# Will this change to a Trainium2 kernel pass its check?

The kernel runs 3 model parts in a row (gte, moonl, ernie) on the 8 cores of one Trainium2 chip. It is written with Tile and Bass and kept as a source tree under src/, which a build step joins into one file. The check builds it, runs it in the instruction-level simulator with the race detector on, and compares the outputs with a reference. The source before the change passes.

## The change

~~~diff
--- a/src/common/sems.py
+++ b/src/common/sems.py
@@ -6,10 +6,10 @@
     "sm", "rd", "dg", "st", "p", "pv", "ls", "nm",
     "nz", "ns", "nc", "nq", "ng", "nl", "nr", "nt", "no",
     "mtd", "op", "gt", "up", "ga", "hd", "dn", "pt", "su",
-    "ro", "mt8", "mtp", "mtc", "lt", "la", "lx", "lz", "ltt", "rk", "rq", "qx", "lp", "kn", "ke", "qo_d", "qo_a", "ko", "rx", "y1", "y3",
+    "ro", "mt8", "mtp", "mtc", "lt", "la", "lx", "lz", "ltt", "rk", "rq", "qx", "lp", "kn", "ke", "qo_d", "qo_a", "ko", "rx", "y1", "fp", "fs",
     "kp", "kev_a", "kev_d", "eq", "er", "erp", "es", "em", "emp", "ew", "ev", "en", "eo", "er2", "er3", "ex", "eg", "eh", "ed", "ef", "ey",
     "rwp", "rw",
-    "hi", "xa", "xx1", "xp1_1", "xp1_2", "xp1_3", "l0", "xk", "xl", "xn", "xr", "xm", "xx2", "xp2_1", "xp2_2", "xp2_3", "l1", "xy", "xo", "xh", "x2A", "xf", "sent",
+    "hi", "xa", "xx1", "xp1_1", "xp1_2", "xp1_3", "l0", "xk", "xl", "xn", "xr", "xm", "xx2", "xp2_1", "xp2_2", "xp2_3", "l1", "xe", "xy", "xo", "xh", "x2A", "xf", "sent",
     "s_mix", "s_x1", "s_part", "s_lat", "s_mmix", "s_h2", "s_mpart", "s_y",
     "done0", "done1", "done2",
 )
--- a/src/ernie/plan.py
+++ b/src/ernie/plan.py
@@ -10,7 +10,7 @@
 MLP = stack(W2, W3, ("ewo", (P, 8, 1024), BF), ("ewu", (P, 8, 384), BF))
 PARTNER = stack(moonl.BASE, moonl.ACT["x2"][0], ("x6", (P, 2, 8, 3), BF), ("xoR", (P, 8, 3), F32))
 ACTS = stack(
-    moonl.ACT["x2"][0], moonl.ACT["mact"][0],
+    KEYS["ewg"][0] + 6 * KB, W1,
     ("esq", (P, 2, 8, 3), BF), ("exg", (P, 2, 8, 3), F32), ("ers", (P, 6), F32), ("eh6", (P, 2, 8, 3), BF), ("qk", (P, 10, 6), F32), ("et", (P, 9, 6), F32), ("eq6", (P, 9, 6), BF),
     ("m1", (P, 48), F32), ("m2", (P, 48), F32), ("m3", (48, 1), F32), ("dg", (48, 48), BF), ("pT", (P, 11, 48), BF), ("pn", (P, 48), F32), ("pvn", (P, 48), F32), ("tot", (P, 48), F32),
     ("emix", (P, 48), BF), ("xoS", (P, 8, 3), F32), ("ex2", (P, 8, 3), F32), ("esq2", (P, 8, 3), BF), ("exg2", (P, 8, 3), F32), ("ers2", (P, 3), F32), ("eh2", (P, 8, 3), BF), ("h2A", (P, 8, 24), BF),
--- a/src/ernie/qkv.py
+++ b/src/ernie/qkv.py
@@ -5,7 +5,7 @@
 from src.common.stream import landed
 def act(k):
     act, e, s = k.nc.scalar, k.e, k.s
-    act.wait_ge(s.y3, 1)
+    act.wait_ge(s.fs, 4)
     act.wait_ge(s.xy, GOT)
     act.activation(e.esq[:], e.x6[:], ACT.Square).then_inc(s.nq, 1)
     act.wait_ge(s.ns, 7)
@@ -29,7 +29,7 @@
     pe.matmul(k.bank.f32(2, 54), k.c.swap_f[:], e.qk[:, 0:9].rearrange("p j n -> p (j n)"), start=True, stop=True).then_inc(s.erp, 1)
 def dve(k):
     dve, e, s = k.nc.vector, k.e, k.s
-    dve.wait_ge(s.y3, 1)
+    dve.wait_ge(s.fs, 4)
     dve.wait_ge(s.xy, GOT)
     dve.tensor_tensor(e.exg[:], e.x6[:], spread(cast(col(k, "ernie_g_a"), 3), 1, 2), op=ALU.mult).then_inc(s.ng, 1)
     dve.wait_ge(s.ng, 5)
--- /dev/null
+++ b/src/moonl/first.py
@@ -0,0 +1,36 @@
+from src.common import exchange
+from src.common.exchange import GOT
+from src.common.isa import ALU
+from src.moonl.config import CFG
+def out(k):
+    return k.bank.f32(0, 96).rearrange("p (m s n) -> p s m n", m=8, s=4)
+def pe(k):
+    pe, m, s = k.nc.tensor, k.m, k.s
+    pe.wait_ge(s.hd, 10)
+    for t in range(8):
+        for f, (_, n) in enumerate(CFG.TILES):
+            hid = m.mhid[:n, f].rearrange("p (s n) -> p s n", s=4)[:, :, 0:3]
+            last = pe.matmul(k.bank.f32(0, 96)[:, 12 * t : 12 * t + 12].rearrange("p (s n) -> p s n", s=4), m.mwd[:n, f, t * 128 : (t + 1) * 128], hid,
+                             start=f == 0, stop=f == len(CFG.TILES) - 1)
+    last.then_inc(s.fp, 1)
+def act(k):
+    act, m, s = k.nc.scalar, k.m, k.s
+    act.wait_ge(s.fp, 1)
+    act.copy(m.fpart[:], out(k)[:, 1:4]).then_inc(s.fp, 1)
+def dve(k):
+    dve, m, s = k.nc.vector, k.m, k.s
+    dve.wait_ge(s.fp, 2)
+    dve.tensor_tensor(m.fsum[:], out(k)[:, 0], m.x2[:, :, 0:3], op=ALU.add).then_inc(s.fs, 1)
+    dve.wait_ge(s.xe, 3 * GOT)
+    for j in range(3):
+        dve.wait_ge(s.fs, j + 1)
+        dve.tensor_tensor(k.e.x6[:, 0] if j == 2 else m.fsum[:], m.fsum[:], m.frecv[:, j], op=ALU.add).then_inc(s.fs, 1)
+def pool(k):
+    pool, m, s = k.nc.gpsimd, k.m, k.s
+    pool.wait_ge(s.fp, 2)
+    for x in range(1, 4):
+        exchange.to_die(k, m.frecv[:, x - 1], m.fpart[:, x - 1], x, s.xe, s.sent)
+def pool_on(k):
+    k.nc.gpsimd.wait_ge(k.s.fs, 4)
+    exchange.to_partner(k, k.e.x6[:, 1], k.e.x6[:, 0], k.s.xy, k.s.s_y)
+
--- a/src/moonl/mlp.py
+++ b/src/moonl/mlp.py
@@ -2,6 +2,7 @@
 from src.common.exchange import GOT
 from src.common.isa import ALU
 from src.common.stream import landed
+from src.moonl import first
 from src.moonl.config import CFG
 def pe(k):
     pe, m, s = k.nc.tensor, k.m, k.s
@@ -11,6 +12,7 @@
     pe.wait_ge(s.xx2, 3 * GOT)
     for g in range(4):
         mlp.up_pe(k, CFG, m.h2[:], m.mwg, m.mwu, g, 6)
+    first.pe(k)
     for slot in (1, 2, 3, 0):
         mlp.down_pe(k, CFG, m.mhid, m.mwd, slot, 6)
 def act(k):
@@ -19,22 +21,24 @@
     for g in range(4):
         mlp.up_act(k, CFG, m.mact, g, 6)
     act.preload_act_table_set(norms.TABLES)
+    first.act(k)
     mlp.parts_act(k, CFG, m.mpart, 4, 3)
 def dve(k):
     dve, m, s = k.nc.vector, k.m, k.s
-    x6 = k.e.x6
     for g in range(4):
         mlp.up_dve(k, CFG, m.mact, m.mhid, g, 6)
+    first.dve(k)
+def finish_dve(k):
+    dve, m, s = k.nc.vector, k.m, k.s
     mlp.sum_dve(k, m.x2[:].rearrange("p t n -> p (t n)"), m.mrecv, m.mu[:], (s.xp2_1, s.xp2_2, s.xp2_3), 3)
     dve.wait_ge(s.dn, 8)
-    first = lambda ap: ap.rearrange("p (t n) -> p t n", t=8)[:, :, 0:3]
-    dve.tensor_tensor(x6[:, 0], first(k.bank.f32(4, 512)), first(m.mu[:]), op=ALU.add).then_inc(s.y3, 1)
     dve.tensor_tensor(m.y1T[:].rearrange("p t n -> p (t n)"), k.bank.f32(4, 512), m.mu[:], op=ALU.add).then_inc(s.y1, 1)
 def pool(k):
     s = k.s
+    first.pool(k)
     for x, arrived in ((1, s.xp2_1), (2, s.xp2_2), (3, s.xp2_3)):
         k.nc.gpsimd.wait_ge(s.pt, 3 + x)
         exchange.to_die(k, k.m.mrecv[:, x - 1], k.m.mpart[:, x - 1], x, arrived, s.s_mpart)
-    k.nc.gpsimd.wait_ge(k.s.y3, 1)
-    exchange.to_partner(k, k.e.x6[:, 1], k.e.x6[:, 0], k.s.xy, k.s.s_y)
+        if x == 1:
+            first.pool_on(k)
 
--- a/src/moonl/plan.py
+++ b/src/moonl/plan.py
@@ -15,10 +15,10 @@
 ACT = stack(
     BASE, ACTS_END,
     ("mixR", (64, 8, 128), BF), ("x2", (P, 8, 64), F32), ("xg2", (P, 8, 64), F32), ("rs2", (P, 64), F32), ("h2", (P, 4, 8, 64), BF),
-    ("mact", (P, 2, 512), F32), ("mhid", (P, 6, 256), BF), ("mpart", (P, 3, 512), BF), ("mrecv", (P, 3, 512), BF), ("y1T", (P, 8, 64), BF),
+    ("mact", (P, 2, 512), F32), ("mhid", (P, 6, 256), BF), ("mpart", (P, 3, 512), BF), ("mrecv", (P, 3, 512), BF), ("fpart", (P, 3, 8, 3), F32), ("frecv", (P, 3, 8, 3), F32), ("fsum", (P, 8, 3), F32), ("y1T", (P, 8, 64), BF),
 )
 LATE = {**stack(ACT["xg2"][0], ACT["rs2"][0], ("mu", (P, 512), F32)), **stack(ACT["mact"][0], ACT["mhid"][0], ("mrows", (64, 1024), BF)),
-        **stack(ACT["mpart"][0], ACT["mrecv"][0], ("sq2", (P, 8, 64), BF)), **stack(ACT["mrecv"][0], ACT["y1T"][0], ("mixT", (P, 8, 64), BF))}
+        **stack(ACT["mpart"][0], ACT["mrecv"][0], ("sq2", (P, 8, 64), BF)), **stack(ACT["mrecv"][0], ACT["fpart"][0], ("mixT", (P, 8, 64), BF))}
 ACT_END = ACT["y1T"][0] + 1024
 PLAN = {**KEEP, **MLP, **OUT, **IN, **ATT, **ACT, **LATE}
 
--- a/src/schedule.py
+++ b/src/schedule.py
@@ -76,7 +76,7 @@
     m_rows.pool(k)
     e_oproj.pool(k)
     e_mlp.pool(k)
-    for sem, sends in ((s.s_mpart, 3), (s.s_y, 1), (s.sent, 7)):
+    for sem, sends in ((s.s_mpart, 3), (s.s_y, 1), (s.sent, 10)):
         nc.gpsimd.wait_ge(sem, sends * SENT)
 def pe(k):
     k.pid_pe = k.nc.tensor.partition_id()
@@ -141,6 +141,7 @@
     m_oproj.dve(k)
     m_mlp.dve(k)
     e_qkv.dve(k)
+    m_mlp.finish_dve(k)
     e_attn.dve(k)
     m_rows.dve(k)
     e_oproj.dve(k)
~~~

## Review

The diff moves the first MoonL columns into a new early path and adds semaphores fp, fs and xe. src/schedule.py, which the diff changes, is read from line 25. In which order does the tensor engine run the stages around m_mlp, e_qkv and e_attn?

~~~text
$ cat -n src/schedule.py | sed -n '25,104p'
25	from src.moonl import oproj as m_oproj
26	from src.moonl import plan as m_plan
27	from src.moonl import proj as m_proj
28	from src.moonl import reorder as m_reorder
29	from src.moonl import rows as m_rows
30	def loads(k):
31	    s, gate = k.s, stream.gate
32	    values = e_loads.values(k)
33	    items = g_loads.own(k) + g_loads.up_w(k) + g_loads.down_w(k) + m_loads.queries(k)
34	    items += [gate(s.s_mix, 2 * SENT)] + m_loads.latent(k)
35	    items += [gate(s.s_x1, 3 * SENT)] + m_loads.out_w(k) + m_loads.gate_up_w(k)
36	    items += [gate(s.s_part, 3 * SENT)] + [gate(s.dn, 4)] + e_loads.keys(k)
37	    items += [gate(s.s_lat, 4 * SENT)] + m_loads.down_w(k) + e_loads.small(k) + e_loads.gate_w(k)
38	    items += [gate(s.s_mmix, SENT)] + values
39	    items += [gate(s.s_h2, 3 * SENT)] + e_loads.queries(k)
40	    items += [gate(s.s_mpart, 3 * SENT), gate(s.s_y, SENT)] + e_loads.out_w(k) + e_loads.up_w(k)
41	    return items
42	def sp(k):
43	    nc, s = k.nc, k.s
44	    first = g_loads.inputs(k) + g_loads.out_w(k) + g_loads.gate_w(k)
45	    stream.issue(k, first, window=sems.RING)
46	    k.pid = nc.sync.partition_id()
47	    rest = loads(k)
48	    k.at = stream.places(first + rest)
49	    stream.issue(k, rest, len(first))
50	    for arrived, n, done in ((s.l0, 2, s.done0), (s.l1, 4, s.done1)):
51	        nc.sync.wait_ge(s.rw, n)
52	        nc.sync.wait_ge(arrived, FIRST_GOT)
53	        nc.sync.nop().then_inc(done, 1)
54	def pool(k):
55	    nc, s = k.nc, k.s
56	    consts.pool(k)
57	    g_qkv.pool_zeros(k)
58	    g_turn.pool(k)
59	    g_qkv.pool(k)
60	    exchange.hello(k)
61	    consts.pool_loads(k)
62	    attention.pool(k, k.ga)
63	    g_attn.pool(k)
64	    g_oproj.pool(k)
65	    m_reorder.pool(k)
66	    g_mlp.pool(k)
67	    m_inp.pool(k)
68	    m_proj.pool(k)
69	    m_lift.pool(k)
70	    g_rows.pool(k)
71	    attention.pool(k, k.ma)
72	    e_mlp.clear(k)
73	    m_attn.pool(k)
74	    m_oproj.pool(k)
75	    m_mlp.pool(k)
76	    m_rows.pool(k)
77	    e_oproj.pool(k)
78	    e_mlp.pool(k)
79	    for sem, sends in ((s.s_mpart, 3), (s.s_y, 1), (s.sent, 7)):
80	        nc.gpsimd.wait_ge(sem, sends * SENT)
81	def pe(k):
82	    k.pid_pe = k.nc.tensor.partition_id()
83	    k.nc.tensor.wait_ge(k.s.ones, 1)
84	    warm.keep(k, 6, 7)
85	    g_turn.pe(k)
86	    g_qkv.pe(k)
87	    g_attn.pe(k, k.ga)
88	    g_turn.pe_own(k)
89	    params.pe(k)
90	    g_oproj.pe(k)
91	    g_mlp.pe(k)
92	    m_inp.pe(k)
93	    m_proj.pe(k)
94	    g_rows.pe(k)
95	    e_keys.pe(k)
96	    m_lift.pe(k)
97	    m_attn.pe(k, k.ma)
98	    m_oproj.pe(k)
99	    m_mlp.pe(k)
100	    e_qkv.pe(k)
101	    e_attn.pe(k)
102	    m_rows.pe(k)
103	    e_oproj.pe(k)
104	    e_mlp.pe(k)
~~~

The schedule shows m_mlp, e_qkv, e_attn, m_rows on the tensor engine (lines 99 to 102); the diff's schedule hunk puts finish_dve between e_qkv.dve and e_attn.dve on the vector engine. The diff edits src/ernie/qkv.py. Which banks and semaphores does each engine use there?

~~~text
$ cat -n src/ernie/qkv.py | sed -n '1,75p'
1	from src.common.consts import col
2	from src.common.exchange import GOT
3	from src.common.isa import ACT, ALU, cast, spread
4	from src.common.norms import act_rstd
5	from src.common.stream import landed
6	def act(k):
7	    act, e, s = k.nc.scalar, k.e, k.s
8	    act.wait_ge(s.y3, 1)
9	    act.wait_ge(s.xy, GOT)
10	    act.activation(e.esq[:], e.x6[:], ACT.Square).then_inc(s.nq, 1)
11	    act.wait_ge(s.ns, 7)
12	    act_rstd(k, k.bank.f32(0, 6), 1024, k.c.eps[:, 1:2], 4, e.ers[:])
13	def pe(k):
14	    pe, e, s = k.nc.tensor, k.e, k.s
15	    pe.wait_ge(s.nq, 5)
16	    for t in range(8):
17	        last = pe.matmul(k.bank.f32(0, 6).rearrange("p (s n) -> p s n", s=2), k.c.ones[:], e.esq[:, :, t, :], start=t == 0, stop=t == 7)
18	    last.then_inc(s.ns, 1)
19	    for name in ("ewk", "ewv", "ewq"):
20	        landed(k, pe, name)
21	    pe.wait_ge(s.no, 6)
22	    ps = k.bank.f32(1, 60).rearrange("p (j s n) -> p j s n", j=10, s=2)
23	    for j in range(10):
24	        w, first = ((e.ewq, 128 * j), (e.ewk, 0), (e.ewv, 0))[max(0, j - 7)]
25	        for t in range(8):
26	            last = pe.matmul(ps[:, j], w[:, t, first : first + 128], e.eh6[:, :, t, :], start=t == 0, stop=t == 7)
27	    last.then_inc(s.eq, 1)
28	    pe.wait_ge(s.er, 1)
29	    pe.matmul(k.bank.f32(2, 54), k.c.swap_f[:], e.qk[:, 0:9].rearrange("p j n -> p (j n)"), start=True, stop=True).then_inc(s.erp, 1)
30	def dve(k):
31	    dve, e, s = k.nc.vector, k.e, k.s
32	    dve.wait_ge(s.y3, 1)
33	    dve.wait_ge(s.xy, GOT)
34	    dve.tensor_tensor(e.exg[:], e.x6[:], spread(cast(col(k, "ernie_g_a"), 3), 1, 2), op=ALU.mult).then_inc(s.ng, 1)
35	    dve.wait_ge(s.ng, 5)
36	    dve.wait_ge(s.nr, 5)
37	    dve.tensor_tensor(e.eh6[:], e.exg[:], spread(e.ers[:].rearrange("p (s n) -> p s n", s=2), 2, 8), op=ALU.mult).then_inc(s.no, 1)
38	    dve.wait_ge(s.eq, 1)
39	    dve.tensor_copy(e.qk[:].rearrange("p j n -> p (j n)"), k.bank.f32(1, 60)).then_inc(s.er, 1)
40	    dve.wait_ge(s.er, 1)
41	    dve.tensor_scalar(e.et[:], e.qk[:, 0:9], k.c.ecs[:, 0:1], None, op0=ALU.mult).then_inc(s.er, 1)
42	    dve.wait_ge(s.er, 2)
43	    dve.wait_ge(s.erp, 1)
44	    dve.scalar_tensor_tensor(e.eq6[:].rearrange("p j n -> p (j n)"), k.bank.f32(2, 54), k.c.ecs[:, 1:2], e.et[:].rearrange("p j n -> p (j n)"), op0=ALU.mult, op1=ALU.add).then_inc(s.er, 1)
~~~

The vector engine in src/ernie/qkv.py waits on y3, xy, ng, nr, eq, er, erp (lines 32 to 43), and PSUM banks 0, 1 and 2 are used at lines 12, 17, 22, 29. The mlp hunks call mlp.up_pe, down_pe, parts_act and sum_dve. Where are these defined, and which increments and waits of hd, pt and dn exist across src/?

~~~text
$ grep -rnE 'def (up|down|parts|sum)_[a-z]+|s\.(hd|pt|dn|y1|gt|up)\b' src
src/gte/mlp.py:37:    dve.wait_ge(s.dn, 4)
src/gte/mlp.py:43:        k.nc.gpsimd.wait_ge(s.pt, x)
src/gte/loads.py:21:def up_w(k):
src/gte/loads.py:23:def down_w(k):
src/ernie/loads.py:21:def up_w(k):
src/moonl/mlp.py:29:    dve.wait_ge(s.dn, 8)
src/moonl/mlp.py:32:    dve.tensor_tensor(m.y1T[:].rearrange("p t n -> p (t n)"), k.bank.f32(4, 512), m.mu[:], op=ALU.add).then_inc(s.y1, 1)
src/moonl/mlp.py:36:        k.nc.gpsimd.wait_ge(s.pt, 3 + x)
src/moonl/rows.py:4:    pe.wait_ge(s.y1, 1)
src/moonl/loads.py:18:def down_w(k):
src/schedule.py:36:    items += [gate(s.s_part, 3 * SENT)] + [gate(s.dn, 4)] + e_loads.keys(k)
src/common/mlp.py:8:def up_pe(k, cfg, xp, wg, wu, g, g0):
src/common/mlp.py:11:        pe.wait_ge(s.hd, g0 + g - 1)
src/common/mlp.py:12:    for w, b, sem in ((wg, g % 2, s.gt), (wu, 2 + g % 2, s.up)):
src/common/mlp.py:19:def up_act(k, cfg, buf, g, g0):
src/common/mlp.py:22:    act.wait_ge(s.gt, g0 + g + 1)
src/common/mlp.py:24:        act.wait_ge(s.hd, g0 + g - 1)
src/common/mlp.py:26:def up_dve(k, cfg, buf, hid, g, g0):
src/common/mlp.py:29:    dve.wait_ge(s.up, g0 + g + 1)
src/common/mlp.py:32:    dve.tensor_tensor(out, buf[: src.shape[0], g % 2, : src.shape[1]], src, op=ALU.mult).then_inc(s.hd, 1)
src/common/mlp.py:33:def down_pe(k, cfg, hid, wd, slot, g0):
src/common/mlp.py:38:            pe.wait_ge(s.hd, g0 + g + 1)
src/common/mlp.py:44:    last.then_inc(s.dn, 1)
src/common/mlp.py:45:def parts_act(k, cfg, part, d0, p0):
src/common/mlp.py:48:        act.wait_ge(s.dn, d0 + x)
src/common/mlp.py:49:        act.copy(part[:, x - 1], k.bank.f32(4 + x, cfg.KT * cfg.TOK)).then_inc(s.pt, 1)
src/common/mlp.py:50:def sum_dve(k, x, recv, u, arrived, u0):
~~~

The diff moves the ACTS stack of src/ernie/plan.py from MoonL's x2 to 6 KB past the start of the KEYS tile ewg. What lies at that offset, and which tiles are stacked there?

~~~text
$ cat -n src/ernie/plan.py | sed -n '1,50p'
1	from src.common.arena import END, KB, W0, W1, W2, W3, stack
2	from src.common.isa import BF, F32, P
3	from src.moonl import plan as moonl
4	LATER = moonl.KEEP["latA"][0]
5	KEEP = {**stack(LATER, LATER + 2 * KB, ("h2R", (24, 1024), BF)), **stack(LATER + 2 * KB, LATER + 5 * KB, ("parts", (P, 8, 192), BF)), **stack(LATER + 5 * KB, LATER + 6 * KB, ("x2A", (P, 8, 24), F32))}
6	KEYS = stack(W0, W1, ("kc", (P, 6, 11, 128), BF), ("ewg", (P, 8, 384), BF))
7	CACHE = stack(W3, W3 + 34 * KB, ("kT", (P, 66, 128), BF), ("vc", (P, 6, 11, 128), BF))
8	PROJ = stack(W3 + 34 * KB, END, ("ewq", (P, 8, 1024), BF))
9	SMALL = stack(W2 + 22 * KB + 512, W3, ("ewk", (P, 8, 128), BF), ("ewv", (P, 8, 128), BF), ("ewd", (P, 3, 1024), BF))
10	MLP = stack(W2, W3, ("ewo", (P, 8, 1024), BF), ("ewu", (P, 8, 384), BF))
11	PARTNER = stack(moonl.BASE, moonl.ACT["x2"][0], ("x6", (P, 2, 8, 3), BF), ("xoR", (P, 8, 3), F32))
12	ACTS = stack(
13	    moonl.ACT["x2"][0], moonl.ACT["mact"][0],
14	    ("esq", (P, 2, 8, 3), BF), ("exg", (P, 2, 8, 3), F32), ("ers", (P, 6), F32), ("eh6", (P, 2, 8, 3), BF), ("qk", (P, 10, 6), F32), ("et", (P, 9, 6), F32), ("eq6", (P, 9, 6), BF),
15	    ("m1", (P, 48), F32), ("m2", (P, 48), F32), ("m3", (48, 1), F32), ("dg", (48, 48), BF), ("pT", (P, 11, 48), BF), ("pn", (P, 48), F32), ("pvn", (P, 48), F32), ("tot", (P, 48), F32),
16	    ("emix", (P, 48), BF), ("xoS", (P, 8, 3), F32), ("ex2", (P, 8, 3), F32), ("esq2", (P, 8, 3), BF), ("exg2", (P, 8, 3), F32), ("ers2", (P, 3), F32), ("eh2", (P, 8, 3), BF), ("h2A", (P, 8, 24), BF),
17	    ("eact", (P, 72), F32), ("ehid", (P, 3, 24), BF), ("epart", (P, 192), BF), ("yT", (P, 8, 24), BF),
18	)
19	ROWS = {**stack(moonl.ACT["mhid"][0], moonl.ACT["mpart"][0], ("erows", (24, 1024), BF)), **stack(moonl.ACT["mact"][0] + 2 * KB, moonl.ACT["mhid"][0], ("hrow", (3, 1024), BF))}
20	PLAN = {**KEEP, **KEYS, **CACHE, **PROJ, **SMALL, **MLP, **PARTNER, **ACTS, **ROWS}
~~~

The helpers are in src/common/mlp.py from line 8 on. In src/ernie/plan.py ewg ends the KEYS stack in W0 to W1, so ACTS would begin at the end of its 6 KB. Hazards: other tiles in the rest of W0, shared PSUM banks, skipped waits, in-order blocking. Which MoonL tiles lie there?

~~~text
$ cat -n src/moonl/plan.py | sed -n '1,30p'
1	from src.common.arena import ACTS, ACTS_END, END, KB, LAND, LAND_END, W1, W2, W3, stack
2	from src.common.isa import BF, F32, P
3	KEEP = stack(LAND + 16 * KB, LAND_END, ("land1", (64, 8, 1024), BF), ("latA", (P, 8, 2, 64), BF), ("krA", (96, 8, 64), BF), ("qA", (96, 8, 128), BF))
4	MLP = {**stack(W1, W2, ("mwd", (P, 6, 1024), BF)), **stack(W2, W3, ("mwg", (P, 8, 704), BF), ("mwu", (P, 8, 704), BF))}
5	OUT = stack(W3 + 34 * KB, END, ("mwo", (P, 8, 1024), BF))
6	IN = stack(W3, W3 + 34 * KB, ("wq9", (P, 9, 12, 128), BF), ("wkv", (P, 8, 288), BF), ("lift", (P, 2, 2, 128), BF), ("tab", (64, 2, 16), BF), ("tab8", (64, 2, 8, 16), BF))
7	BASE = ACTS + 1920 + 960 + 1536
8	ATT = stack(
9	    BASE, ACTS_END,
10	    ("msq", (P, 6, 64), BF), ("mxg", (P, 8, 64), F32), ("mrs", (P, 64), F32), ("h", (P, 8, 64), BF), ("csT", (P, 2, 64), BF), ("qn", (P, 8, 64), BF), ("qr", (P, 2, 2, 64), BF),
11	    ("mt", (P, 4, 2, 64), F32), ("kt", (64, 4, 16), F32), ("ss", (64, 1), F32), ("junk", (64, 256), BF), ("lat", (64, 256), BF), ("kr", (64, 32), BF), ("latT", (P, 2, 64), BF),
12	    ("krT", (96, 64), BF), ("latP", (P, 2, 512), BF), ("mq", (P, 2, 512), BF), ("mk", (P, 2, 512), BF), ("mv", (P, 4, 2, 65), BF), ("mpT", (P, 2, 4, 512), BF),
13	    ("mdiag", (P, 8, 128), BF), ("mmx", (P, 8), F32), ("mrc", (P, 2, 4), F32), ("mix", (P, 4, 128), BF),
14	)
15	ACT = stack(
16	    BASE, ACTS_END,
17	    ("mixR", (64, 8, 128), BF), ("x2", (P, 8, 64), F32), ("xg2", (P, 8, 64), F32), ("rs2", (P, 64), F32), ("h2", (P, 4, 8, 64), BF),
18	    ("mact", (P, 2, 512), F32), ("mhid", (P, 6, 256), BF), ("mpart", (P, 3, 512), BF), ("mrecv", (P, 3, 512), BF), ("y1T", (P, 8, 64), BF),
19	)
20	LATE = {**stack(ACT["xg2"][0], ACT["rs2"][0], ("mu", (P, 512), F32)), **stack(ACT["mact"][0], ACT["mhid"][0], ("mrows", (64, 1024), BF)),
21	        **stack(ACT["mpart"][0], ACT["mrecv"][0], ("sq2", (P, 8, 64), BF)), **stack(ACT["mrecv"][0], ACT["y1T"][0], ("mixT", (P, 8, 64), BF))}
22	ACT_END = ACT["y1T"][0] + 1024
23	PLAN = {**KEEP, **MLP, **OUT, **IN, **ATT, **ACT, **LATE}
~~~

The grep pointed to src/common/mlp.py lines 8 to 50 for the MLP helpers. Which banks do the up, down, part and sum stages use, and which waits stand before the writes of banks 0 to 3?

~~~text
$ cat -n src/common/mlp.py | sed -n '1,65p'
1	from src.common.isa import ALU
2	SLOTS = 4
3	def bank(k, cfg, b, g, j):
4	    n = SLOTS * cfg.TOK
5	    return k.bank.f32(b, n, rows=(0, cfg.TILES[cfg.GROUPS[g][0]][1]), at=j * n)
6	def whole(k, cfg, b, g):
7	    return k.bank.f32(b, len(cfg.GROUPS[g]) * SLOTS * cfg.TOK, rows=(0, cfg.TILES[cfg.GROUPS[g][0]][1]))
8	def up_pe(k, cfg, xp, wg, wu, g, g0):
9	    pe, s = k.nc.tensor, k.s
10	    if g >= 2:
11	        pe.wait_ge(s.hd, g0 + g - 1)
12	    for w, b, sem in ((wg, g % 2, s.gt), (wu, 2 + g % 2, s.up)):
13	        for j, f in enumerate(cfg.GROUPS[g]):
14	            first, n = cfg.TILES[f]
15	            out = bank(k, cfg, b, g, j).rearrange("p (s n) -> p s n", s=SLOTS)
16	            for t in range(cfg.KT):
17	                last = pe.matmul(out, w[:, t, first : first + n], xp[:, :, t, :], start=t == 0, stop=t == cfg.KT - 1)
18	        last.then_inc(sem, 1)
19	def up_act(k, cfg, buf, g, g0):
20	    act, s = k.nc.scalar, k.s
21	    src = whole(k, cfg, g % 2, g)
22	    act.wait_ge(s.gt, g0 + g + 1)
23	    if g >= 2:
24	        act.wait_ge(s.hd, g0 + g - 1)
25	    act.activation(buf[: src.shape[0], g % 2, : src.shape[1]], src, cfg.FUNC).then_inc(s.ga, 1)
26	def up_dve(k, cfg, buf, hid, g, g0):
27	    dve, s = k.nc.vector, k.s
28	    src, tiles = whole(k, cfg, 2 + g % 2, g), cfg.GROUPS[g]
29	    dve.wait_ge(s.up, g0 + g + 1)
30	    dve.wait_ge(s.ga, g0 + g + 1)
31	    out = hid[: src.shape[0], tiles[0] : tiles[-1] + 1, :].rearrange("p m n -> p (m n)")
32	    dve.tensor_tensor(out, buf[: src.shape[0], g % 2, : src.shape[1]], src, op=ALU.mult).then_inc(s.hd, 1)
33	def down_pe(k, cfg, hid, wd, slot, g0):
34	    pe, s = k.nc.tensor, k.s
35	    ps = k.bank.f32(4 + slot, cfg.KT * cfg.TOK)
36	    for g, tiles in enumerate(cfg.GROUPS):
37	        if slot == 1:
38	            pe.wait_ge(s.hd, g0 + g + 1)
39	        for f in tiles:
40	            n = cfg.TILES[f][1]
41	            for m in range(cfg.KT):
42	                last = pe.matmul(ps[:, m * cfg.TOK : (m + 1) * cfg.TOK], wd[:n, f, m * 128 : (m + 1) * 128], hid[:n, f, slot * cfg.TOK : (slot + 1) * cfg.TOK],
43	                                 start=f == 0 and m == 0, stop=f == len(cfg.TILES) - 1 and m == cfg.KT - 1)
44	    last.then_inc(s.dn, 1)
45	def parts_act(k, cfg, part, d0, p0):
46	    act, s = k.nc.scalar, k.s
47	    for x in range(1, SLOTS):
48	        act.wait_ge(s.dn, d0 + x)
49	        act.copy(part[:, x - 1], k.bank.f32(4 + x, cfg.KT * cfg.TOK)).then_inc(s.pt, 1)
50	def sum_dve(k, x, recv, u, arrived, u0):
51	    dve, s = k.nc.vector, k.s
52	    for j in range(SLOTS - 1):
53	        dve.wait_ge(arrived[j], 16)
54	        if j:
55	            dve.wait_ge(s.su, u0 + j)
56	        dve.tensor_tensor(u, u if j else x, recv[:, j], op=ALU.add).then_inc(s.su, 1)
57	    dve.wait_ge(s.su, u0 + SLOTS - 1)
~~~

Region bounds W0, W1, W2, W3, END and stack come from src.common.arena, per line 1 of src/ernie/plan.py. Which values do they have, and which plan stacks across src/ use W0, W1, ACTS_END or BASE?

~~~text
$ grep -rnE '\bW[0-3]\b|\bEND\b|ACTS_END|\bBASE\b|ACT_END|def stack' src
src/gte/plan.py:1:from src.common.arena import ACTS, ACTS_END, KB, LAND, W0, W1, W2, W3, stack
src/gte/plan.py:4:MLP = stack(W0, W1, ("wg", (P, 6, 768), BF), ("wu", (P, 6, 768), BF), ("wd", (P, 6, 768), BF))
src/gte/plan.py:5:WO = stack(W1, W2, ("woA", (P, 4, 768), BF), ("woB", (P, 2, 768), BF))
src/gte/plan.py:7:    W2, W3,
src/gte/plan.py:12:    ACTS, ACTS_END,
src/gte/plan.py:16:OWN = stack(ACTS_END - 3 * KB, ACTS_END, ("xo", (80, 768), BF), ("xoT", (P, 6, 80), BF))
src/gte/plan.py:18:    ACTS + 1920, ACTS_END - 3 * KB,
src/ernie/plan.py:1:from src.common.arena import END, KB, W0, W1, W2, W3, stack
src/ernie/plan.py:6:KEYS = stack(W0, W1, ("kc", (P, 6, 11, 128), BF), ("ewg", (P, 8, 384), BF))
src/ernie/plan.py:7:CACHE = stack(W3, W3 + 34 * KB, ("kT", (P, 66, 128), BF), ("vc", (P, 6, 11, 128), BF))
src/ernie/plan.py:8:PROJ = stack(W3 + 34 * KB, END, ("ewq", (P, 8, 1024), BF))
src/ernie/plan.py:9:SMALL = stack(W2 + 22 * KB + 512, W3, ("ewk", (P, 8, 128), BF), ("ewv", (P, 8, 128), BF), ("ewd", (P, 3, 1024), BF))
src/ernie/plan.py:10:MLP = stack(W2, W3, ("ewo", (P, 8, 1024), BF), ("ewu", (P, 8, 384), BF))
src/ernie/plan.py:11:PARTNER = stack(moonl.BASE, moonl.ACT["x2"][0], ("x6", (P, 2, 8, 3), BF), ("xoR", (P, 8, 3), F32))
src/moonl/plan.py:1:from src.common.arena import ACTS, ACTS_END, END, KB, LAND, LAND_END, W1, W2, W3, stack
src/moonl/plan.py:4:MLP = {**stack(W1, W2, ("mwd", (P, 6, 1024), BF)), **stack(W2, W3, ("mwg", (P, 8, 704), BF), ("mwu", (P, 8, 704), BF))}
src/moonl/plan.py:5:OUT = stack(W3 + 34 * KB, END, ("mwo", (P, 8, 1024), BF))
src/moonl/plan.py:6:IN = stack(W3, W3 + 34 * KB, ("wq9", (P, 9, 12, 128), BF), ("wkv", (P, 8, 288), BF), ("lift", (P, 2, 2, 128), BF), ("tab", (64, 2, 16), BF), ("tab8", (64, 2, 8, 16), BF))
src/moonl/plan.py:7:BASE = ACTS + 1920 + 960 + 1536
src/moonl/plan.py:9:    BASE, ACTS_END,
src/moonl/plan.py:16:    BASE, ACTS_END,
src/moonl/plan.py:22:ACT_END = ACT["y1T"][0] + 1024
src/common/arena.py:6:ACTS, ACTS_END = 58 * KB, 97 * KB
src/common/arena.py:7:W0, W1, W2, W3, END = 97 * KB, 125 * KB, 137 * KB, 171 * KB, 223 * KB + 512
src/common/arena.py:11:def stack(start, end, *items):
~~~

Bounds from src/common/arena.py: W0 97 KB, W1 125 KB; kc takes 16896 bytes and ewg 6144, so ACTS gets 119.5 to 125 KB, in GTE's W0 weights and no MoonL tile of src/moonl/plan.py. The diff puts finish_dve between e_qkv.dve and e_attn.dve in order. What does src/ernie/attn.py wait on and which counts and banks does it use?

~~~text
$ cat -n src/ernie/attn.py | sed -n '1,60p'
1	from src.common.isa import ACT, ALU, AX, spread
2	from src.common.stream import landed
3	from src.ernie.config import COLS, NK, SCALE, SEQ, SPLIT
4	PARTS = ((3, 0, SPLIT), (4, SPLIT, NK - SPLIT))
5	def bank(k, part):
6	    b, _, n = PARTS[part]
7	    return k.bank.f32(b, COLS * n).rearrange("p (t c) -> p t c", c=COLS)
8	def pe(k):
9	    pe, e, s = k.nc.tensor, k.e, k.s
10	    pe.wait_ge(s.er, 3)
11	    pe.wait_ge(s.kev_d, 9)
12	    pe.wait_ge(s.kev_a, 8)
13	    new = k.bank.f32(5, COLS)
14	    for j in range(SEQ):
15	        q = e.eq6[:, 0:8, j]
16	        pe.matmul(new[:, 8 * j : 8 * j + 8], e.eq6[:, 8, j : j + 1].to_broadcast([128, 128]), q, start=j == 0, stop=j == SEQ - 1)
17	    for part, (_, first, n) in enumerate(PARTS):
18	        for t in range(n):
19	            for j in range(SEQ):
20	                last = pe.matmul(bank(k, part)[:, t, 8 * j : 8 * j + 8], e.kT[:, 11 * j + first + t, :], e.eq6[:, 0:8, j], start=t == 0 and j == 0, stop=t == n - 1 and j == SEQ - 1)
21	        last.then_inc(s.es, 1)
22	    pe.wait_ge(s.em, 4)
23	    pe.transpose(k.bank.f32(6, 128, rows=(0, COLS)), e.m1[:], k.c.id_f[:]).then_inc(s.emp, 1)
24	    pe.wait_ge(s.em, 6)
25	    for part, (_, _, n) in enumerate(PARTS):
26	        pe.matmul(bank(k, part), k.c.ones[:COLS, :], spread(e.dg[:], 1, n), start=False, stop=True, skip_group_check=True).then_inc(s.emp, 1)
27	    pe.matmul(new, k.c.ones[:COLS, :], e.dg[:], start=False, stop=True, skip_group_check=True).then_inc(s.emp, 1)
28	    landed(k, pe, "vc")
29	    pe.wait_ge(s.ew, 2)
30	    for t in range(NK):
31	        last = pe.matmul(k.bank.f32(0, COLS), k.c.ones[:], e.pT[:, t, :], start=t == 0, stop=t == NK - 1)
32	    last.then_inc(s.ev, 1)
33	    for j in range(SEQ):
34	        for t in range(NK):
35	            last = pe.matmul(k.bank.f32(1, COLS)[:, 8 * j : 8 * j + 8], e.vc[:, j, t, :], e.pT[:, t, 8 * j : 8 * j + 8], start=t == 0, stop=t == NK - 1)
36	    last.then_inc(s.ev, 1)
37	def act(k):
38	    act, e, s = k.nc.scalar, k.e, k.s
39	    for part, (_, first, n) in enumerate(PARTS):
40	        act.wait_ge(s.emp, 2 + part)
41	        act.activation(e.pT[:, first : first + n, :], bank(k, part), ACT.Exp, scale=SCALE).then_inc(s.ew, 1)
42	    act.wait_ge(s.emp, 4)
43	    act.activation(e.pn[:], k.bank.f32(5, COLS), ACT.Exp, scale=SCALE).then_inc(s.ew, 1)
44	def dve(k):
45	    dve, e, s = k.nc.vector, k.e, k.s
46	    for part, dst in enumerate((e.m1, e.m2)):
47	        dve.wait_ge(s.es, part + 1)
48	        dve.tensor_reduce(dst[:], bank(k, part).rearrange("p t c -> p c t"), axis=AX.X, op=ALU.max).then_inc(s.em, 1)
49	    dve.wait_ge(s.em, 1)
50	    dve.tensor_tensor(e.m1[:], e.m1[:], k.bank.f32(5, COLS), op=ALU.max).then_inc(s.em, 1)
51	    dve.wait_ge(s.em, 3)
52	    dve.tensor_tensor(e.m1[:], e.m1[:], e.m2[:], op=ALU.max).then_inc(s.em, 1)
53	    dve.wait_ge(s.emp, 1)
54	    dve.tensor_reduce(e.m3[:], k.bank.f32(6, 128, rows=(0, COLS)), axis=AX.X, op=ALU.max).then_inc(s.em, 1)
55	    dve.wait_ge(s.em, 5)
56	    dve.tensor_scalar(e.dg[:], k.c.id[:COLS, :COLS], e.m3[:], -1.0, op0=ALU.mult, op1=ALU.mult).then_inc(s.em, 1)
57	    groups = lambda ap: ap.rearrange("p (j g) -> p j g", g=8)
58	    dve.wait_ge(s.ew, 3)
59	    dve.tensor_tensor(groups(e.pvn[:]), groups(e.pn[:]), spread(e.qk[:, 9, :], 2, 8), op=ALU.mult).then_inc(s.en, 1)
60	    dve.wait_ge(s.ev, 1)
~~~

The diff's first.pool and first.pool_on call exchange.to_die and exchange.to_partner with semaphores sent, xe, xy and s_y. Which addresses, semaphores and queue does each call use?

~~~text
$ cat -n src/common/exchange.py | sed -n '1,75p'
1	from concourse.replica_groups import PhysicalAddress, get_dma_mask_from_physical, get_hbm_peer, logical_to_physical_core_id
2	ARMS = 128
3	SENT = 16
4	FIRST_BITS = {1: 16, 2: 16, 3: 16, 4: 8, 5: 8, 6: 8, 7: 8}
5	FIRST_GOT = sum(FIRST_BITS.values())
6	GOT = 16
7	def to_all(k, dst, src, arrived, sent, kind, pattern, **sizes):
8	    k.nc.gpsimd.remote_dma_broadcast_einops(dst, src, remote_sem=arrived, local_sem=sent, sizes=sizes or None, **{kind: pattern})
9	def hello(k):
10	    k.nc.gpsimd.wait_ge(k.s.ones, 2)
11	    to_all(k, k.c.hello[:], k.c.zero[0:16, 0:16], k.s.hi, k.s.sent, "repeat", "R p f -> S p R f")
12	def to_partner(k, dst, src, arrived, sent):
13	    for arm in k.nc.gpsimd.switch_core_id(n=ARMS):
14	        peer = get_hbm_peer(arm.pa)
15	        k.nc.gpsimd.remote_dma(dst, src, remote_sem=arrived, local_sem=sent, pid=peer.peer_pid, routing_id=peer.peer_routing_id,
16	                               dma_engine_mask=peer.peer_dma_mask)
17	def to_die(k, dst, src, x, arrived, sent):
18	    for arm in k.nc.gpsimd.switch_core_id(n=ARMS):
19	        peer = PhysicalAddress.from_phys(logical_to_physical_core_id(arm.logical ^ x))
20	        mask = get_dma_mask_from_physical(arm.pa.phys, peer.phys)
21	        assert mask == 0xFFFF, (arm.logical, x, mask)
22	        k.nc.gpsimd.remote_dma(dst, src, remote_sem=arrived, local_sem=sent, pid=peer.pnc, routing_id=peer.rid, dma_engine_mask=mask)
23	def route_to_first(arm):
24	    first = PhysicalAddress.from_phys(logical_to_physical_core_id(arm.logical - arm.logical % 8))
25	    return first, get_dma_mask_from_physical(arm.pa.phys, first.phys)
26	def to_first(k, slots, src, arrived):
27	    for arm in k.nc.gpsimd.switch_core_id(n=ARMS):
28	        r = arm.logical % 8
29	        if r:
30	            first, mask = route_to_first(arm)
31	            assert mask.bit_count() == FIRST_BITS[r], (arm.logical, mask)
32	            k.nc.gpsimd.remote_dma(slots[r], src, remote_sem=arrived, local_sem=k.s.sent, pid=first.pnc, routing_id=first.rid, dma_engine_mask=mask)
33	            k.nc.gpsimd.sem_inc(arrived, FIRST_GOT)
34	        if r == 0 or FIRST_BITS[r] < SENT:
35	            k.nc.gpsimd.sem_inc(k.s.sent, SENT - FIRST_BITS.get(r, 0))
~~~

The diff raises the final wait on sent from 7 to 10, and first.pe needs mwd landed. Which other lines wait on or pass sent, xy, su, no, nr, y3 or x6, so that new counts or moved orders could meet them?

~~~text
$ grep -rnE 's\.sent\b|\(s\.su\b|s\.y3|s\.xy|landed\(k, [a-z]+, .(mwd|mwg)|x6\b|wait_ge\(s\.(ng|nr|no|nq|ns), |clear|ALIGN|mixR|u0' src
src/gte/mlp.py:13:    pe.wait_ge(s.no, 1)
src/gte/mlp.py:15:    pe.wait_ge(s.nr, 1)
src/gte/mlp.py:35:    dve.wait_ge(s.no, 2)
src/gte/rows.py:4:    pe.wait_ge(s.no, 3)
src/gte/oproj.py:53:    k.nc.gpsimd.wait_ge(s.no, 1)
src/ernie/mlp.py:37:def clear(k):
src/ernie/plan.py:11:PARTNER = stack(moonl.BASE, moonl.ACT["x2"][0], ("x6", (P, 2, 8, 3), BF), ("xoR", (P, 8, 3), F32))
src/ernie/qkv.py:8:    act.wait_ge(s.y3, 1)
src/ernie/qkv.py:9:    act.wait_ge(s.xy, GOT)
src/ernie/qkv.py:10:    act.activation(e.esq[:], e.x6[:], ACT.Square).then_inc(s.nq, 1)
src/ernie/qkv.py:11:    act.wait_ge(s.ns, 7)
src/ernie/qkv.py:15:    pe.wait_ge(s.nq, 5)
src/ernie/qkv.py:21:    pe.wait_ge(s.no, 6)
src/ernie/qkv.py:32:    dve.wait_ge(s.y3, 1)
src/ernie/qkv.py:33:    dve.wait_ge(s.xy, GOT)
src/ernie/qkv.py:34:    dve.tensor_tensor(e.exg[:], e.x6[:], spread(cast(col(k, "ernie_g_a"), 3), 1, 2), op=ALU.mult).then_inc(s.ng, 1)
src/ernie/qkv.py:35:    dve.wait_ge(s.ng, 5)
src/ernie/qkv.py:36:    dve.wait_ge(s.nr, 5)
src/ernie/oproj.py:17:    pe.wait_ge(s.nq, 6)
src/ernie/oproj.py:21:    pe.wait_ge(s.no, 7)
src/ernie/oproj.py:33:    act.wait_ge(s.ns, 8)
src/ernie/oproj.py:39:    dve.tensor_tensor(e.ex2[:], out(k)[:, :, 0:3], e.x6[:, 0], op=ALU.add).then_inc(s.ex, 1)
src/ernie/oproj.py:46:    dve.wait_ge(s.ng, 6)
src/ernie/oproj.py:47:    dve.wait_ge(s.nr, 6)
src/ernie/oproj.py:57:    exchange.to_partner(k, e.xoR[:], e.xoS[:], s.xo, s.sent)
src/ernie/oproj.py:59:    exchange.to_all(k, e.h2R[:], e.hrow[:], s.xh, s.sent, "repeat", "R i n -> S (R i) n")
src/moonl/proj.py:10:    pe.wait_ge(s.no, 4)
src/moonl/mlp.py:10:    pe.wait_ge(s.no, 5)
src/moonl/mlp.py:25:    x6 = k.e.x6
src/moonl/mlp.py:31:    dve.tensor_tensor(x6[:, 0], first(k.bank.f32(4, 512)), first(m.mu[:]), op=ALU.add).then_inc(s.y3, 1)
src/moonl/mlp.py:38:    k.nc.gpsimd.wait_ge(k.s.y3, 1)
src/moonl/mlp.py:39:    exchange.to_partner(k, k.e.x6[:, 1], k.e.x6[:, 0], k.s.xy, k.s.s_y)
src/moonl/attn.py:48:    exchange.to_all(k, m.mixR[:], m.mix[:], k.s.xm, k.s.s_mmix, "rearrange", "R (S i) b n -> S (b i) R n", i=16)
src/moonl/plan.py:17:    ("mixR", (64, 8, 128), BF), ("x2", (P, 8, 64), F32), ("xg2", (P, 8, 64), F32), ("rs2", (P, 64), F32), ("h2", (P, 4, 8, 64), BF),
src/moonl/inp.py:25:    dve.wait_ge(s.no, 3)
src/moonl/oproj.py:18:        last = pe.transpose(k.bank.bf(6, 512)[:, 64 * r : 64 * r + 64], m.mixR[:, r, :], k.c.id[:64, :64])
src/schedule.py:72:    e_mlp.clear(k)
src/schedule.py:79:    for sem, sends in ((s.s_mpart, 3), (s.s_y, 1), (s.sent, 7)):
src/common/mlp.py:50:def sum_dve(k, x, recv, u, arrived, u0):
src/common/mlp.py:55:            dve.wait_ge(s.su, u0 + j)
(54 lines in all)
~~~

The earlier lines show src/ernie/attn.py line 10 waiting er 3, which src/ernie/qkv.py line 44 meets before finish_dve reads bank 4, while attn.py PARTS puts part 1 in bank 4. The other two waits are kev_d 9 and kev_a 8. Which lines increment or pass kev_d and kev_a, and do any belong to finish_dve's later work?

~~~text
$ grep -rnE 'kev_|s\.er\b|bank\.(f32|bf)\(4|s\.mwd|"mwd"|xx2' src
src/gte/turn.py:29:        last = pe.transpose(k.bank.bf(4, 2, at=2 * part), k.c.b_rows[:, 128 * part : 128 * part + 128], k.c.id[:2, :2])
src/gte/turn.py:63:    nc.vector.tensor_copy(c.qkb[:], k.bank.bf(4, 4)).then_inc(s.par, 1)
src/gte/mlp.py:38:    norms.ln_dve_sum(k, 1, tiles(k.bank.f32(4, 480)), tiles(g.u[:]), g.zb[:], g.z[:])
src/gte/attn.py:18:        return k.bank.f32(4 + (5 * h + i) % 2, 320)
src/ernie/mlp.py:27:    act.activation(e.eact[:], k.bank.f32(4, 72), ACT.Silu).then_inc(s.eh, 1)
src/ernie/attn.py:10:    pe.wait_ge(s.er, 3)
src/ernie/attn.py:11:    pe.wait_ge(s.kev_d, 9)
src/ernie/attn.py:12:    pe.wait_ge(s.kev_a, 8)
src/ernie/qkv.py:28:    pe.wait_ge(s.er, 1)
src/ernie/qkv.py:39:    dve.tensor_copy(e.qk[:].rearrange("p j n -> p (j n)"), k.bank.f32(1, 60)).then_inc(s.er, 1)
src/ernie/qkv.py:40:    dve.wait_ge(s.er, 1)
src/ernie/qkv.py:41:    dve.tensor_scalar(e.et[:], e.qk[:, 0:9], k.c.ecs[:, 0:1], None, op0=ALU.mult).then_inc(s.er, 1)
src/ernie/qkv.py:42:    dve.wait_ge(s.er, 2)
src/ernie/qkv.py:44:    dve.scalar_tensor_tensor(e.eq6[:].rearrange("p j n -> p (j n)"), k.bank.f32(2, 54), k.c.ecs[:, 1:2], e.et[:].rearrange("p j n -> p (j n)"), op0=ALU.mult, op1=ALU.add).then_inc(s.er, 1)
src/ernie/oproj.py:23:        last = pe.transpose(k.bank.bf(4, 1024, rows=(0, 3))[:, t * 128 : t * 128 + 128], e.eh2[:, t, :], k.c.id[:])
src/ernie/oproj.py:50:    dve.tensor_copy(e.hrow[:], k.bank.bf(4, 1024, rows=(0, 3))).then_inc(s.er3, 1)
src/ernie/keys.py:4:    return k.bank.f32(4 + g % 4, 128 * len(GROUPS[g]))
src/ernie/keys.py:13:            pe.wait_ge(s.kev_a if g % 2 else s.kev_d, g // 2 - 1)
src/ernie/keys.py:23:    take(k, k.nc.scalar, k.nc.scalar.copy, k.s.kev_a, 1)
src/ernie/keys.py:25:    take(k, k.nc.vector, k.nc.vector.tensor_copy, k.s.kev_d, 0)
src/moonl/proj.py:53:    pk = k.bank.f32(4, 32, rows=(0, 64))
src/moonl/mlp.py:8:    for name in ("mwg", "mwu", "mwd"):
src/moonl/mlp.py:11:    pe.wait_ge(s.xx2, 3 * GOT)
src/moonl/mlp.py:31:    dve.tensor_tensor(x6[:, 0], first(k.bank.f32(4, 512)), first(m.mu[:]), op=ALU.add).then_inc(s.y3, 1)
src/moonl/mlp.py:32:    dve.tensor_tensor(m.y1T[:].rearrange("p t n -> p (t n)"), k.bank.f32(4, 512), m.mu[:], op=ALU.add).then_inc(s.y1, 1)
src/moonl/attn.py:10:        return k.bank.f32(4 + b % 2, 512 - 128 * b)
src/moonl/plan.py:4:MLP = {**stack(W1, W2, ("mwd", (P, 6, 1024), BF)), **stack(W2, W3, ("mwg", (P, 8, 704), BF), ("mwu", (P, 8, 704), BF))}
src/moonl/loads.py:20:    return pieces("mwd", m.mwd[:, 0:5], src[0:640, :].rearrange("(t p) n -> p t n", p=128), 2) + [load("mwd", m.mwd[0:64, 5], src[640:704, :])]
src/moonl/oproj.py:46:        exchange.to_die(k, k.m.h2[:, x], k.m.h2[:, 0], x, k.s.xx2, k.s.s_h2)
src/common/mlp.py:35:    ps = k.bank.f32(4 + slot, cfg.KT * cfg.TOK)
src/common/mlp.py:49:        act.copy(part[:, x - 1], k.bank.f32(4 + x, cfg.KT * cfg.TOK)).then_inc(s.pt, 1)
src/common/sems.py:10:    "kp", "kev_a", "kev_d", "eq", "er", "erp", "es", "em", "emp", "ew", "ev", "en", "eo", "er2", "er3", "ex", "eg", "eh", "ed", "ef", "ey",
src/common/sems.py:12:    "hi", "xa", "xx1", "xp1_1", "xp1_2", "xp1_3", "l0", "xk", "xl", "xn", "xr", "xm", "xx2", "xp2_1", "xp2_2", "xp2_3", "l1", "xy", "xo", "xh", "x2A", "xf", "sent",
~~~

The lines read so far do not show the scalar and vector engine lists of src/schedule.py beyond line 104. Where do the stages that raise kev_d and kev_a stand against m_mlp.dve, e_qkv.dve and the new finish_dve on the vector engine?

~~~text
$ cat -n src/schedule.py | sed -n '105,165p'
105	    e_mlp.finish_pe(k)
106	def act(k):
107	    consts.act_loads(k)
108	    k.nc.scalar.preload_act_table_set("natural_log_exp_and_others")
109	    g_turn.act(k)
110	    g_qkv.act(k)
111	    attention.act(k, k.ga)
112	    g_turn.act_own(k)
113	    g_oproj.act(k)
114	    g_mlp.act(k)
115	    m_inp.act(k)
116	    m_proj.act(k)
117	    e_keys.act(k)
118	    m_lift.act(k)
119	    attention.act(k, k.ma)
120	    m_oproj.act(k)
121	    m_mlp.act(k)
122	    e_qkv.act(k)
123	    e_attn.act(k)
124	    e_oproj.act(k)
125	    e_mlp.act(k)
126	    e_mlp.finish_act(k)
127	def dve(k):
128	    k.pid_dve = k.nc.vector.partition_id()
129	    g_turn.dve(k)
130	    g_qkv.dve(k)
131	    attention.dve(k, k.ga)
132	    params.dve(k)
133	    g_oproj.dve(k)
134	    g_mlp.dve(k)
135	    m_inp.dve(k)
136	    m_proj.dve(k)
137	    g_rows.dve(k)
138	    e_keys.dve(k)
139	    m_lift.dve(k)
140	    attention.dve(k, k.ma)
141	    m_oproj.dve(k)
142	    m_mlp.dve(k)
143	    e_qkv.dve(k)
144	    e_attn.dve(k)
145	    m_rows.dve(k)
146	    e_oproj.dve(k)
147	    e_mlp.dve(k)
148	    e_mlp.finish_dve(k)
149	def run(tc, ins, outs):
150	    nc = tc.nc
151	    k = SimpleNamespace(tc=tc, nc=nc, ins=ins, outs=outs, s=sems.make(tc), bank=arena.Banks(nc), tables=consts.tables(nc))
152	    k.c, k.g, k.m, k.e = (arena.place(nc, p) for p in (consts.PLAN, g_plan.PLAN, m_plan.PLAN, e_plan.PLAN))
153	    s = k.s
154	    k.ga, k.ma = g_attn.describe(k), m_attn.describe(k)
155	    placed = [t[:] for part in (k.c, k.g, k.m, k.e) for t in vars(part).values()] + [k.bank.all[:]]
156	    rows = {s.done0: k.g.land0[:], s.done1: k.m.land1[:]}
157	    done = {(sem, 1): [t] for sem, t in rows.items()} | {(s.done2, 2): [t for t in placed if all(t.tensor.name != r.tensor.name for r in rows.values())]}
158	    with tc.tile_critical(name="layers", done=done):
159	        for program in (sp, pool, pe, act, dve):
160	            program(k)
161	    out = outs[0][:, :].rearrange("(j r) d -> j r d", r=8)
162	    with tc.If(k.pid == 0):
163	        nc.sync.dma_start(out[16:80], k.g.land0[0:64])
164	        nc.sync.dma_start(out[0:16], k.g.land0[64:80])
165	        nc.sync.dma_start(outs[1][:, :].rearrange("(i r) d -> i r d", r=8), k.m.land1[:])
~~~

kev_a and kev_d are raised by src/ernie/keys.py lines 23 and 25, in e_keys.act and e_keys.dve, which stand at src/schedule.py lines 117 and 138, before m_mlp.act and m_mlp.dve, so neither wait covers finish_dve. Does the check report the resulting unordered read and write of PSUM bank 4?

## Verdict

1. The change computes x6 early from bank 0 and moves the read of bank 4 for y1T into finish_dve, behind e_qkv.dve.
2. Before, src/moonl/mlp.py line 32 read bank 4 ahead of e_qkv.dve on the vector engine. er 3 (src/ernie/qkv.py line 44) followed that read, and src/ernie/attn.py line 10 waits er 3.
3. Now er 3 is raised before finish_dve. PE passes line 10; kev_d 9 and kev_a 8 come from e_keys, much earlier (src/schedule.py lines 117 and 138). PARTS gives part 1 bank 4, so attn.py line 20 writes it while finish_dve may still wait for xp2 and read it. Nothing read orders the two. This hazard should fire.
4. Bank 0: hd 10 follows the group 2 reads; first.dve reads it before fs 4, and qkv.py line 15 waits nq 5, raised behind fs 4. This hazard is closed.
5. ACTS: 119.5 to 125 KB lies behind ewg (16896 plus 6144 bytes from 97 KB); the plans show only GTE weights there otherwise. The exact end of use was not read, likely safe.
6. Blocking: first.pool sends wait only fp 2, so fs 4 needs no later send of the same queue; finish_dve needs no e_attn result. No cycle was seen.
7. Open: remote frecv and x6 writes over attention tiles and mixR, only partly read; the landed wait for mwd stands in the loop of src/moonl/mlp.py line 8. These weigh less than step 3.

Forecast: data race.

## The check

~~~text
tile_stack_gte_moonl_ernie.py: 44 modules, 1752 lines
E   concourse.bass_interp.WorkerRaceCondition: Worker process crashed during simulation: 1 (exit code 1), 2 (exit code 1), 3 (exit code 1), 6 (exit code 1)
E   Worker 1 raised bass_rust.PsumBankConflict: PSUM bank conflict (core 0): DVE READ(banks) and the earlier PE WRITE(banks) both use PSUM bank 4, partitions 0-31, and nothing orders them: the earlier instruction is PE instruction #1428 and engine DVE is only synchronized with PE instructions through #1356. Two engines may not access one 2048-byte PSUM bank within the same 32-partition quadrant at the same time, reads included and whether or not their bytes overlap (here partitions 0-127 on PE and 0-127 on DVE): the bank is one single-ported RAM per partition and the hardware does not arbitrate. On trn2 the NEFF runs to completion and NRT reports TRAINIUM_NC_ERROR_TYPE_PSUM_COLLISION (NRT_EXEC_COMPLETED_WITH_ERR, code 1004), a colliding read can return corrupted data and a colliding Activation or DVE write is mostly dropped; measured for every pairing of a PE write, an Activation read or write and a DVE read or write in one block, clean across quadrants and across banks. Order the two with a semaphore wait, or put them on different banks. (neuron-cc's scheduler fences such pairs, in 
E   Prior Instruction I-8400 :  PE Matmult out=[dt.float32@banks_set+2280:[[4096, 128], [1, 8]]] in=[dt.bfloat16@timed_kernel/eq6_234_set+5:[[54, 128], [6, 8]], dt.bfloat16@timed_kernel/kT_218_set+8320:[[8448, 128], [1, 128]]] start_tensor_calc=False stop_tensor_calc=True tile_size=(128, 128) tile_position=(0, 0)  update:S[es]++1 layer=timed_kernel
E   Current Instruction I-9220 : DVE TensorTensor wait:S[dn]>=8 out=[dt.bfloat16@timed_kernel/y1T_208_set:[[512, 128], [1, 512]]] in=[dt.float32@banks_set+2048:[[4096, 128], [1, 512]], dt.float32@timed_kernel/mu_209_set:[[512, 128], [1, 512]]] op=AluOpType.add  update:S[y1]++1 layer=timed_kernel
E   Prior WRITE AP: PhysicalAccessPattern(ap=[[4096, 128], [1, 8]], offset=2280, dtype=dt.float32, dynamic_ap_info=None, memref='banks', memsetref='banks_set', shape_register=None, bass_ap=None)
E   Current READ AP: PhysicalAccessPattern(ap=[[4096, 128], [1, 512]], offset=2048, dtype=dt.float32, dynamic_ap_info=None, memref='banks', memsetref='banks_set', shape_register=None, bass_ap=None)
E   Prior Instruction Traceback:
E     File "test_sim_stack_gte_moonl_ernie.py", line 1161, in test_tile_stack_gte_moonl_ernie
E       _rtest()
E     File "test_sim_stack_gte_moonl_ernie.py", line 867, in test_tile_stack_gte_moonl_ernie
E       _ret = tile_stack_gte_moonl_ernie_kernel(tc, ins, outs)
E     File "src/main.py:6, in tile_stack_gte_moonl_ernie_kernel
E       schedule__run(tc, ins, outs)
E     File "src/schedule.py:161, in schedule__run
E       program(k)
E     File "src/schedule.py:101, in schedule__pe
E       ernie_attn__pe(k)
E     File "src/ernie/attn.py:20, in ernie_attn__pe
E       last = pe.matmul(ernie_attn__bank(k, part)[:, t, 8 * j : 8 * j + 8], e.kT[:, 11 * j + first + t, :], e.eq6[:, 0:8, j], start=t == 0 and j == 0, stop=t == n - 1 and j == ernie_config__SEQ - 1)
E   Current Instruction Traceback:
E     File "test_sim_stack_gte_moonl_ernie.py", line 1161, in test_tile_stack_gte_moonl_ernie
E       _rtest()
E     File "test_sim_stack_gte_moonl_ernie.py", line 867, in test_tile_stack_gte_moonl_ernie
E       _ret = tile_stack_gte_moonl_ernie_kernel(tc, ins, outs)
E     File "src/main.py:6, in tile_stack_gte_moonl_ernie_kernel
E       schedule__run(tc, ins, outs)
E     File "src/schedule.py:161, in schedule__run
E       program(k)
E     File "src/schedule.py:144, in schedule__dve
E       moonl_mlp__finish_dve(k)
E     File "src/moonl/mlp.py:35, in moonl_mlp__finish_dve
E       dve.tensor_tensor(m.y1T[:].rearrange("p t n -> p (t n)"), k.bank.f32(4, 512), m.mu[:], op=common_isa__ALU.add).then_inc(s.y1, 1)
E   (The other workers' errors are in this exception's `raised`, and on stderr.)
1 failed
~~~

## Finding the cause

The check reports a PSUM bank 4 conflict: PE writes it at src/ernie/attn.py line 20 while DVE reads it at src/moonl/mlp.py line 35. One cure moves attn part 1 to bank 2, last read on DVE ahead of er 3. Which banks does the rest of src/ernie/attn.py use, and does anything still read the part banks late?

~~~text
$ cat -n src/ernie/attn.py | sed -n '44,85p'
44	def dve(k):
45	    dve, e, s = k.nc.vector, k.e, k.s
46	    for part, dst in enumerate((e.m1, e.m2)):
47	        dve.wait_ge(s.es, part + 1)
48	        dve.tensor_reduce(dst[:], bank(k, part).rearrange("p t c -> p c t"), axis=AX.X, op=ALU.max).then_inc(s.em, 1)
49	    dve.wait_ge(s.em, 1)
50	    dve.tensor_tensor(e.m1[:], e.m1[:], k.bank.f32(5, COLS), op=ALU.max).then_inc(s.em, 1)
51	    dve.wait_ge(s.em, 3)
52	    dve.tensor_tensor(e.m1[:], e.m1[:], e.m2[:], op=ALU.max).then_inc(s.em, 1)
53	    dve.wait_ge(s.emp, 1)
54	    dve.tensor_reduce(e.m3[:], k.bank.f32(6, 128, rows=(0, COLS)), axis=AX.X, op=ALU.max).then_inc(s.em, 1)
55	    dve.wait_ge(s.em, 5)
56	    dve.tensor_scalar(e.dg[:], k.c.id[:COLS, :COLS], e.m3[:], -1.0, op0=ALU.mult, op1=ALU.mult).then_inc(s.em, 1)
57	    groups = lambda ap: ap.rearrange("p (j g) -> p j g", g=8)
58	    dve.wait_ge(s.ew, 3)
59	    dve.tensor_tensor(groups(e.pvn[:]), groups(e.pn[:]), spread(e.qk[:, 9, :], 2, 8), op=ALU.mult).then_inc(s.en, 1)
60	    dve.wait_ge(s.ev, 1)
61	    dve.tensor_tensor(e.tot[:], k.bank.f32(0, COLS), e.pn[:], op=ALU.add).then_inc(s.en, 1)
62	    dve.wait_ge(s.en, 2)
63	    dve.reciprocal(e.tot[:], e.tot[:]).then_inc(s.en, 1)
64	    dve.wait_ge(s.ev, 2)
65	    dve.tensor_tensor(e.pvn[:], k.bank.f32(1, COLS), e.pvn[:], op=ALU.add).then_inc(s.en, 1)
66	    dve.wait_ge(s.en, 4)
67	    dve.tensor_tensor(e.emix[:], e.pvn[:], e.tot[:], op=ALU.mult).then_inc(s.en, 1)
~~~

The choice of a bank for part 1 depends on other users of bank 2 and on who waits for y1. Which lines in src/ernie use bank accessors, PARTS, warm, s.sent or s.y1?

~~~text
$ grep -rnE 'bank\.(f32|bf|all)|PARTS|warm\.|s\.sent|s\.y1' src/ernie
src/ernie/mlp.py:12:        out = k.bank.f32(bank, 72).rearrange("p (f n) -> p f n", f=FT)
src/ernie/mlp.py:18:    y = k.bank.f32(6, 192).rearrange("p (t n) -> p t n", t=8)
src/ernie/mlp.py:27:    act.activation(e.eact[:], k.bank.f32(4, 72), ACT.Silu).then_inc(s.eh, 1)
src/ernie/mlp.py:29:    act.copy(e.epart[:], k.bank.f32(6, 192)).then_inc(s.ed, 1)
src/ernie/mlp.py:34:    dve.tensor_tensor(e.ehid[:].rearrange("p f n -> p (f n)"), e.eact[:], k.bank.f32(5, 72), op=ALU.mult).then_inc(s.eh, 1)
src/ernie/mlp.py:53:        last = pe.matmul(k.bank.f32(7, 192), k.c.id[:], e.parts[:, r, :], start=r == 0, stop=r == 7)
src/ernie/mlp.py:58:            last = pe.transpose(k.bank.bf(half, 512, rows=(0, 24))[:, t * 128 : t * 128 + 128], e.yT[:, 4 * half + t, :], k.c.id[:])
src/ernie/mlp.py:65:    dve.tensor_tensor(out, k.bank.f32(7, 192).rearrange("p (t r i) -> p t r i", t=8, r=8), e.x2A[:].rearrange("p r (t i) -> p t r i", t=8), op=ALU.add).then_inc(s.ey, 1)
src/ernie/mlp.py:67:    dve.tensor_copy(e.erows[:, 0:512], k.bank.bf(0, 512, rows=(0, 24))).then_inc(s.done2, 1)
src/ernie/mlp.py:71:    act.copy(e.erows[:, 512:1024], k.bank.bf(1, 512, rows=(0, 24))).then_inc(s.done2, 1)
src/ernie/attn.py:4:PARTS = ((3, 0, SPLIT), (4, SPLIT, NK - SPLIT))
src/ernie/attn.py:6:    b, _, n = PARTS[part]
src/ernie/attn.py:7:    return k.bank.f32(b, COLS * n).rearrange("p (t c) -> p t c", c=COLS)
src/ernie/attn.py:13:    new = k.bank.f32(5, COLS)
src/ernie/attn.py:17:    for part, (_, first, n) in enumerate(PARTS):
src/ernie/attn.py:23:    pe.transpose(k.bank.f32(6, 128, rows=(0, COLS)), e.m1[:], k.c.id_f[:]).then_inc(s.emp, 1)
src/ernie/attn.py:25:    for part, (_, _, n) in enumerate(PARTS):
src/ernie/attn.py:31:        last = pe.matmul(k.bank.f32(0, COLS), k.c.ones[:], e.pT[:, t, :], start=t == 0, stop=t == NK - 1)
src/ernie/attn.py:35:            last = pe.matmul(k.bank.f32(1, COLS)[:, 8 * j : 8 * j + 8], e.vc[:, j, t, :], e.pT[:, t, 8 * j : 8 * j + 8], start=t == 0, stop=t == NK - 1)
src/ernie/attn.py:39:    for part, (_, first, n) in enumerate(PARTS):
src/ernie/attn.py:43:    act.activation(e.pn[:], k.bank.f32(5, COLS), ACT.Exp, scale=SCALE).then_inc(s.ew, 1)
src/ernie/attn.py:50:    dve.tensor_tensor(e.m1[:], e.m1[:], k.bank.f32(5, COLS), op=ALU.max).then_inc(s.em, 1)
src/ernie/attn.py:54:    dve.tensor_reduce(e.m3[:], k.bank.f32(6, 128, rows=(0, COLS)), axis=AX.X, op=ALU.max).then_inc(s.em, 1)
src/ernie/attn.py:61:    dve.tensor_tensor(e.tot[:], k.bank.f32(0, COLS), e.pn[:], op=ALU.add).then_inc(s.en, 1)
src/ernie/attn.py:65:    dve.tensor_tensor(e.pvn[:], k.bank.f32(1, COLS), e.pvn[:], op=ALU.add).then_inc(s.en, 1)
src/ernie/qkv.py:12:    act_rstd(k, k.bank.f32(0, 6), 1024, k.c.eps[:, 1:2], 4, e.ers[:])
src/ernie/qkv.py:17:        last = pe.matmul(k.bank.f32(0, 6).rearrange("p (s n) -> p s n", s=2), k.c.ones[:], e.esq[:, :, t, :], start=t == 0, stop=t == 7)
src/ernie/qkv.py:22:    ps = k.bank.f32(1, 60).rearrange("p (j s n) -> p j s n", j=10, s=2)
src/ernie/qkv.py:29:    pe.matmul(k.bank.f32(2, 54), k.c.swap_f[:], e.qk[:, 0:9].rearrange("p j n -> p (j n)"), start=True, stop=True).then_inc(s.erp, 1)
src/ernie/qkv.py:39:    dve.tensor_copy(e.qk[:].rearrange("p j n -> p (j n)"), k.bank.f32(1, 60)).then_inc(s.er, 1)
src/ernie/qkv.py:44:    dve.scalar_tensor_tensor(e.eq6[:].rearrange("p j n -> p (j n)"), k.bank.f32(2, 54), k.c.ecs[:, 1:2], e.et[:].rearrange("p j n -> p (j n)"), op0=ALU.mult, op1=ALU.add).then_inc(s.er, 1)
src/ernie/oproj.py:8:    return k.bank.f32(2, 48).rearrange("p (t n) -> p t n", t=8)
src/ernie/oproj.py:19:        last = pe.matmul(k.bank.f32(3, 3), k.c.ones[:], e.esq2[:, t, :], start=t == 0, stop=t == 7)
src/ernie/oproj.py:23:        last = pe.transpose(k.bank.bf(4, 1024, rows=(0, 3))[:, t * 128 : t * 128 + 128], e.eh2[:, t, :], k.c.id[:])
src/ernie/oproj.py:27:        last = pe.transpose(k.bank.bf(5, 192)[:, 24 * t : 24 * t + 24], e.h2R[:, t * 128 : t * 128 + 128], k.c.id[:24, :24])
src/ernie/oproj.py:34:    act_rstd(k, k.bank.f32(3, 3), 1024, k.c.eps[:, 1:2], 5, e.ers2[:])
src/ernie/oproj.py:50:    dve.tensor_copy(e.hrow[:], k.bank.bf(4, 1024, rows=(0, 3))).then_inc(s.er3, 1)
src/ernie/oproj.py:52:    dve.tensor_copy(e.h2A[:].rearrange("p t n -> p (t n)"), k.bank.bf(5, 192)).then_inc(s.er3, 1)
src/ernie/oproj.py:57:    exchange.to_partner(k, e.xoR[:], e.xoS[:], s.xo, s.sent)
src/ernie/oproj.py:59:    exchange.to_all(k, e.h2R[:], e.hrow[:], s.xh, s.sent, "repeat", "R i n -> S (R i) n")
(41 lines in all)
~~~

m_rows.pe follows e_attn.pe on the tensor engine. Which banks and waits appear in src/moonl/rows.py, so that a bank 2 reader there or a writer of bank 4 ahead of y1 would show?

~~~text
$ grep -rnE 'bank|wait_ge|def ' src/moonl/rows.py
2:def pe(k):
4:    pe.wait_ge(s.y1, 1)
6:        last = pe.transpose(k.bank.bf(7, 1024, rows=(0, 64))[:, t * 128 : t * 128 + 128], m.y1T[:, t, :], k.c.id[:])
8:def dve(k):
10:    dve.wait_ge(s.rwp, 2)
11:    dve.tensor_copy(m.mrows[:], k.bank.bf(7, 1024, rows=(0, 64))).then_inc(s.rw, 1)
12:    dve.wait_ge(s.rw, 3)
14:def pool(k):
15:    k.nc.gpsimd.wait_ge(k.s.rw, 3)
~~~

The final waits of src/schedule.py now expect 10 sends on sent. Which lines across src/ hand sent to an exchange or raise or wait on it?

~~~text
$ grep -rnE '\.sent\b|to_first\(|hello\(' src
src/gte/rows.py:16:    exchange.to_first(k, [k.g.land0[:, r, :] for r in range(8)], k.g.rows[:], k.s.l0)
src/ernie/mlp.py:47:    exchange.to_first(k, [e.parts[:, r, :] for r in range(8)], e.epart[:], s.xf)
src/ernie/oproj.py:57:    exchange.to_partner(k, e.xoR[:], e.xoS[:], s.xo, s.sent)
src/ernie/oproj.py:59:    exchange.to_all(k, e.h2R[:], e.hrow[:], s.xh, s.sent, "repeat", "R i n -> S (R i) n")
src/ernie/oproj.py:60:    exchange.to_first(k, [e.x2A[:, r, :] for r in range(8)], flat(e.ex2), s.x2A)
src/moonl/first.py:32:        exchange.to_die(k, m.frecv[:, x - 1], m.fpart[:, x - 1], x, s.xe, s.sent)
src/moonl/rows.py:16:    exchange.to_first(k, [k.m.land1[:, r, :] for r in range(8)], k.m.mrows[:], k.s.l1)
src/schedule.py:60:    exchange.hello(k)
src/schedule.py:79:    for sem, sends in ((s.s_mpart, 3), (s.s_y, 1), (s.sent, 10)):
src/common/exchange.py:9:def hello(k):
src/common/exchange.py:11:    to_all(k, k.c.hello[:], k.c.zero[0:16, 0:16], k.s.hi, k.s.sent, "repeat", "R p f -> S p R f")
src/common/exchange.py:23:def route_to_first(arm):
src/common/exchange.py:26:def to_first(k, slots, src, arrived):
src/common/exchange.py:30:            first, mask = route_to_first(arm)
src/common/exchange.py:32:            k.nc.gpsimd.remote_dma(slots[r], src, remote_sem=arrived, local_sem=k.s.sent, pid=first.pnc, routing_id=first.rid, dma_engine_mask=mask)
src/common/exchange.py:35:            k.nc.gpsimd.sem_inc(k.s.sent, SENT - FIRST_BITS.get(r, 0))
~~~

The lines show the part banks last read before ew 2, which PE awaits at src/ernie/attn.py line 29; src/moonl/rows.py uses bank 7 behind y1, and oproj.py uses bank 2 later on PE. The sends on sent add to 10. Does moving part 1 to bank 2 let the check pass?

The message names PSUM bank 4: the PE matmul of src/ernie/attn.py line 20 writes it while the DVE read for y1T at src/moonl/mlp.py line 35 is unordered with it. The schedule hunk placed finish_dve after e_qkv.dve, so er 3 (src/ernie/qkv.py line 44) is raised before that read. PE waits er 3 at attn.py line 10; kev_d 9 and kev_a 8 come from the earlier e_keys. Part 1 in PARTS uses bank 4, hence the write can meet the read. Bank 2 is free there: its last read is line 44 of qkv.py, which raises er 3, and the next writer, oproj.py, stands on PE behind the ew 2 wait. The later bank 4 writer in oproj.py stands behind y1 in m_rows.pe.

~~~diff
--- a/src/ernie/attn.py
+++ b/src/ernie/attn.py
@@ -1,7 +1,7 @@
 from src.common.isa import ACT, ALU, AX, spread
 from src.common.stream import landed
 from src.ernie.config import COLS, NK, SCALE, SEQ, SPLIT
-PARTS = ((3, 0, SPLIT), (4, SPLIT, NK - SPLIT))
+PARTS = ((3, 0, SPLIT), (2, SPLIT, NK - SPLIT))
 def bank(k, part):
     b, _, n = PARTS[part]
     return k.bank.f32(b, COLS * n).rearrange("p (t c) -> p t c", c=COLS)
~~~

The bank 4 conflict should go away without a new wait, since er 3 orders the bank 2 read before the part 1 matmuls, and the early attention should still overlap the full MLP sum. The check likely passes; remote writes into frecv and x6 are the remaining doubt.

~~~text
tile_stack_gte_moonl_ernie.py: 44 modules, 1752 lines
Relative error of output 0 in the simulator: 3.685e-03
Relative error of output 1 in the simulator: 6.470e-03
Relative error of output 2 in the simulator: 8.091e-03
1 passed
~~~

## Why

The change moves the DVE read of PSUM bank 4 for y1T into finish_dve, behind e_qkv.dve. That stage raises er to 3 at src/ernie/qkv.py line 44, so the PE wait for er 3 at src/ernie/attn.py line 10 no longer covers the read. The waits on kev_d and kev_a are met by the earlier e_keys. PE can then write part 1 into bank 4 at line 20 while the read is due. The first run raised PsumBankConflict on these two instructions. With only part 1 moved to bank 2, the check passed.

In the source before the change and in the version that passed, the last DVE read of earlier contents in part 1's bank came no later than the instruction raising er to 3; in the failing version it came after.

Read before the verdict: src/schedule.py:25-104, src/ernie/qkv.py:1-75, src/ernie/plan.py:1-50, src/moonl/plan.py:1-30, src/common/mlp.py:1-65, src/ernie/attn.py:1-60, src/common/exchange.py:1-75, src/schedule.py:105-165.
